# Will this change to a Trainium2 kernel pass its check?

The kernel runs 3 model parts in a row (fnetb, mingru, cerebras) on the 8 cores of one Trainium2 chip. It is written with Tile and Bass and kept as a source tree under src/, which a build step joins into one file. The check builds it, runs it in the instruction-level simulator with the race detector on, and compares the outputs with a reference. The source before the change passes.

## The change

~~~diff
--- a/src/cerebras/heads.py
+++ b/src/cerebras/heads.py
@@ -1,7 +1,7 @@
 from concourse import mybir
 from src.common import ring
 from src.common.ready import nudge
-from src.common.tick import wait
+from src.common.tick import wait, waits
 from src.cerebras.config import K_BIAS, Q_BIAS
 A = mybir.AluOpType
 IDENTITY = mybir.ActivationFunctionType.Identity
@@ -9,6 +9,7 @@
     return ap.rearrange("p (b h) -> p h b", h=3)[:, i]
 def query_and_key(core, ready):
     c, mem, counts, order = core, core.mem, {}, list(ready)
+    waits(c.PE, c.second_read)
     for bank, n in ((2, "q"), (3, "k")):
         w = c.stream.use(*(f"c{n}{k}" for k in range(3)))
         for i in range(3):
--- a/src/mingru/blocks.py
+++ b/src/mingru/blocks.py
@@ -1,6 +1,6 @@
 from concourse import bass, mybir
 from src.common import sums
-from src.common.tick import wait
+from src.common.tick import wait, waits
 ADD = mybir.AluOpType.add
 def mark_own(core):
     c, own, ident = core, core.mem["own"], core.mem["ident"]
@@ -23,7 +23,7 @@
 def second(core):
     c, mem = core, core.mem
     wait(c.DVE, *c.links.pair[4].now)
-    wait(c.DVE, *c.second_sent)
+    waits(c.DVE, c.second_read)
     c.dve.by(c.DVE.tensor_tensor(mem["keep"][:], mem["send"][:], mem["recv4"][:], op=ADD))
     c.holds(c.dve, *c.names("keep", "send", "recv4"))
 
--- a/src/plan.py
+++ b/src/plan.py
@@ -28,8 +28,8 @@
     rows.insert(rows.index(down[3]), lambda: core.stream.keep(DEEP))
     deep, shallow = (lambda: core.stream.keep(DEEP)), (lambda: core.stream.keep(DEPTH))
     rows += [*gates[1:3], shallow, *gates[3:], *keys(2, 4), *y, *o, *keys(4, 7), deep, *gated[:2], *early(0, 2), *keys(7, 10), *gated[2:], shallow]
-    rows += [*gated_down, *early(2, 4), deep, *early(4, 8), *keys(10, 14), shallow, *keys(14, 16), *heads[:2], ("block sent",), *heads[2:3], ("rows sent",)]
-    rows += [*heads[3:6], *later(8, 12), *heads[6:], *later(12, 16), *dense[:4]]
+    rows += [*gated_down, *early(2, 4), deep, *early(4, 8), *keys(10, 14), shallow, *keys(14, 16), *later(8, 10), ("block sent",), *heads[:2], ("rows sent",)]
+    rows += [*heads[2:6], *later(10, 12), *heads[6:], *later(12, 16), *dense[:4]]
     rows += [("mixed",), lambda: core.stream.cut_at(SHORT), *dense[4:7], ("summed",), *dense[7:9], lambda: core.stream.cut_at(RUN), *dense[9:]]
     core.stream.list(rows)
 
--- a/src/schedule.py
+++ b/src/schedule.py
@@ -126,29 +126,29 @@
     wait(c.ACT, *c.rows_sent)
     ready = turn_over(c, 2, summed, mingru.EPS, False, mem["xt0"], mingru.MLP_GAIN, keep=mem["keep"], idle=16, function=F.Silu)
     counts = gated.up(c, mem["xt0"], ready)
+    preload(c, F.Sqrt)
     c.stream.pump()
     sums.send(c, 3, blocks.product(c, 0, counts), s=0)
     c.marks["block sent"] = c.sum_sent
     c.stream.pump()
-    second = blocks.product(c, 1, counts)
-    c.keys.flip("adadada")
-    return second
-def hand_over(c, second):
+    c.keys.flip("adadadada")
+    return counts
+def hand_over(c, counts):
     summed = sums.receive(c, 3)
     rows = c.mem["rows"]
     a, d = sums.copy(c, 0, rows, [n for _, n in summed])
+    c.second = blocks.product(c, 1, counts)
     wait(c.POOL, *c.links.cast.now)
     wait(c.POOL, c.act, a)
     wait(c.POOL, c.dve, d)
     of = lambda t, r: t[64 * (r % 2) : 64 * (r % 2) + 64]
     c.marks["rows sent"] = c.pool, c.links.fan_out(c.links.rows, c.mem["row_in"][:], lambda r: of(rows[:], r))
     c.stream.pump()
-    counted = norm.stats(c, [rows[:, 0:384], rows[:, 384:768]], cerebras.EPS, True, [(c.act, a), (c.dve, d)])
-    wait(c.POOL, *counted[0])
+    counted = norm.stats(c, [rows[:, 0:384], rows[:, 384:768]], cerebras.EPS, True, [(c.act, a), (c.dve, d)], quick=True)
+    wait(c.POOL, *counted[1])
     stat = c.mem["stat"][:, 0:4]
     v = c.links.fan_out(c.links.stats, c.mem["stat_in"][:, 0:4], lambda r: of(stat, r), (c.links.rows, c.links.stats))
     x_slice, row_in = c.mem["x_slice"], c.mem["row_in"]
-    c.second_sent = c.dve, sums.send(c, 4, second)[1]
     c.sliced = c.links.swap(c.links.slices, lambda h: x_slice[64 * h : 64 * h + 64, :], lambda r: row_in[:, 192 * (r % 4) : 192 * (r % 4) + 192])
     c.holds(c.pool, *c.names("rows", "row_in", "x_slice", "stat", "stat_in"))
     c.holds(c.dve, rows)
@@ -156,10 +156,12 @@
 def attention(c, arrived):
     mem = c.mem
     c.stream.pump()
-    c.keys.flip("aaaaaaaddad")
+    c.keys.flip("adadadada")
     assert c.keys.n == BANKS
     c.stream.pump()
     normalized = intake.normalize(c, arrived)
+    a, d = sums.send(c, 4, c.second)
+    c.second_read = [(c.act, a), (c.dve, d)]
     warm(c, 24)
     ready = intake.flip(c, normalized)
     warm(c, 6)
~~~

## Review

The change moves the second product, the second send, and rows of the weight stream in src/schedule.py and src/plan.py. What do lines 100 to 179 of src/schedule.py show about the order of calls around hand_over and attention?

~~~text
$ cat -n src/schedule.py | sed -n '100,179p'
100	    c.holds(c.dve, mem["keep"])
101	    c.holds(c.act, mem["keep"])
102	    preload(c, F.Sigmoid)
103	    gates.forget_and_feed(c, mem["xt1"], 0, ready[0])
104	    begun = sides.begin(c, mem["xt1"])
105	    gates.forget_and_feed(c, mem["xt1"], 1, ready[1])
106	    joined = carry.join(c, scan.ends(c))
107	    sided = sides.end(c, mem["xt1"], begun)
108	    carry.exchange(c, joined)
109	    c.stream.pump()
110	    c.late = Late(c.ACT, c.rank_on_act)
111	    prepared = trail.prepare(c, sided)
112	    c.keys.flip("aaaaaaaa")
113	    received = carry.receive(c)
114	    c.keys.flip("aaaaa")
115	    counts = trail.trail(c, carry.combine(c, received), prepared)
116	    c.stream.pump()
117	    product = lambda s: out.product(c, s, "go", 6, lambda f: (c.dve, counts[s, f]), "out_bias")
118	    sums.send(c, 2, product(1))
119	    preload(c, F.Sqrt)
120	    product(0)
121	def gated_part(c):
122	    mem = c.mem
123	    c.keys.flip("adada")
124	    summed = sums.receive(c, 2)
125	    c.stream.pump()
126	    wait(c.ACT, *c.rows_sent)
127	    ready = turn_over(c, 2, summed, mingru.EPS, False, mem["xt0"], mingru.MLP_GAIN, keep=mem["keep"], idle=16, function=F.Silu)
128	    counts = gated.up(c, mem["xt0"], ready)
129	    c.stream.pump()
130	    sums.send(c, 3, blocks.product(c, 0, counts), s=0)
131	    c.marks["block sent"] = c.sum_sent
132	    c.stream.pump()
133	    second = blocks.product(c, 1, counts)
134	    c.keys.flip("adadada")
135	    return second
136	def hand_over(c, second):
137	    summed = sums.receive(c, 3)
138	    rows = c.mem["rows"]
139	    a, d = sums.copy(c, 0, rows, [n for _, n in summed])
140	    wait(c.POOL, *c.links.cast.now)
141	    wait(c.POOL, c.act, a)
142	    wait(c.POOL, c.dve, d)
143	    of = lambda t, r: t[64 * (r % 2) : 64 * (r % 2) + 64]
144	    c.marks["rows sent"] = c.pool, c.links.fan_out(c.links.rows, c.mem["row_in"][:], lambda r: of(rows[:], r))
145	    c.stream.pump()
146	    counted = norm.stats(c, [rows[:, 0:384], rows[:, 384:768]], cerebras.EPS, True, [(c.act, a), (c.dve, d)])
147	    wait(c.POOL, *counted[0])
148	    stat = c.mem["stat"][:, 0:4]
149	    v = c.links.fan_out(c.links.stats, c.mem["stat_in"][:, 0:4], lambda r: of(stat, r), (c.links.rows, c.links.stats))
150	    x_slice, row_in = c.mem["x_slice"], c.mem["row_in"]
151	    c.second_sent = c.dve, sums.send(c, 4, second)[1]
152	    c.sliced = c.links.swap(c.links.slices, lambda h: x_slice[64 * h : 64 * h + 64, :], lambda r: row_in[:, 192 * (r % 4) : 192 * (r % 4) + 192])
153	    c.holds(c.pool, *c.names("rows", "row_in", "x_slice", "stat", "stat_in"))
154	    c.holds(c.dve, rows)
155	    return v
156	def attention(c, arrived):
157	    mem = c.mem
158	    c.stream.pump()
159	    c.keys.flip("aaaaaaaddad")
160	    assert c.keys.n == BANKS
161	    c.stream.pump()
162	    normalized = intake.normalize(c, arrived)
163	    warm(c, 24)
164	    ready = intake.flip(c, normalized)
165	    warm(c, 6)
166	    q, k = heads.query_and_key(c, ready)
167	    preload(c, F.Exp)
168	    multiplied = scores.multiply(c, q, k)
169	    blocks.second(c)
170	    scored = scores.cached(c, c.keys, q)
171	    new = scores.new(c, multiplied)
172	    c.stream.pump()
173	    d, a, spread = weights.rows(c, scored, new)
174	    v = heads.value(c)
175	    ready = weights.columns(c, d, a)
176	    mix.new(c, spread, v)
177	    mixed = mix.cached(c, ready)
178	    preload(c, F.Sqrt)
179	    mix.exchange(c, mixed)
~~~

Lines 130 to 152 of src/schedule.py show the second product made before flip and sent at line 151; the change makes it after sums.copy and sends it after intake.normalize. Which helpers do lines 1 to 80 name, with BANKS and preload?

~~~text
$ cat -n src/schedule.py | sed -n '1,80p'
1	from concourse import mybir
2	from src import plan
3	from src.cerebras import config as cerebras, dense, finish as last, heads, intake, mix, out as output, prepare, scores, weights, widen
4	from src.cerebras.keys import BANKS, Keys
5	from src.common import consts, norm, sums
6	from src.common.arena import BF
7	from src.common.core import Core
8	from src.common.flip import flip
9	from src.common.held import Late, Places, slots
10	from src.common.ready import preload, spare, warm
11	from src.common.tick import wait
12	from src.fnetb import angles, columns, config as fnetb, down, finish, tables, tokens, up
13	from src.mingru import blocks, carry, config as mingru, gates, out, scan, sides, trail, up as gated
14	F = mybir.ActivationFunctionType
15	def run(tc, ins, outs):
16	    c = Core(tc, ins, outs)
17	    plan.place(c)
18	    plan.stream(c)
19	    c.turned, c.keys, c.pairs, c.scanned = [], Keys(c), 0, [0, 0]
20	    c.parts = [[c.nc.dram_tensor(f"gather{i}{n}", [256, 768], BF) for n in range(4)] for i in (0, 1)]
21	    c.third = c.nc.dram_tensor("gather2", [128, 1536], BF)
22	    with c.section("all layers"):
23	        fnet_layer(c)
24	        gates_part(c)
25	        attention(c, hand_over(c, gated_part(c)))
26	        dense_part(c)
27	    wide = lambda ap: ap.rearrange("(a b) d -> a (b d)", b=4)
28	    stores = [(wide(outs[i][256 * n : 256 * n + 256, :]), wide(part[:, :])) for i, parts in enumerate(c.parts) for n, part in enumerate(parts)]
29	    for some in (stores, [(outs[2][:, :], c.third[:, :])]):
30	        store(c, some)
31	def store(c, pairs):
32	    for arm in c.tc.SwitchCoreId([mybir.EngineType.SP], n=128):
33	        if arm.logical % 8 == 0:
34	            for out, source in pairs:
35	                c.SP.dma_start(out=out, in_=source)
36	def send_rows(c, i, mine):
37	    v = c.links.to_root(i, lambda r: c.parts[i][r // 2][128 * (r % 2) : 128 * (r % 2) + 128, :], mine)
38	    c.rows_sent = (c.pool, v)
39	    c.holds(c.pool, *c.names("keep", "rows"), *c.parts[i])
40	def fnet_layer(c):
41	    consts.load(c)
42	    tables.load(c)
43	    c.stream.pump()
44	    consts.build(c)
45	    c.slots = [slots(c.DVE, c.rank_on_dve), slots(c.ACT, c.rank_on_act)]
46	    c.places = Places(c.DVE, c.rank_on_dve)
47	    blocks.mark_own(c)
48	    c.owned = c.dve.now
49	    warm(c, 36)
50	    c.links.greet(c.table[5].now)
51	    spare(c)
52	    angles.turn(c, 0)
53	    angles.turn(c, 1)
54	    for k in range(8):
55	        if k + 2 < 8:
56	            angles.turn(c, k + 2)
57	        tokens.add(c, k)
58	    ready = tokens.evacuate(c)
59	    sums.send(c, 0, columns.product(c, 1, ready))
60	    columns.product(c, 0, ready)
61	    c.columns.build(0)
62	    preload(c, F.Sqrt)
63	    summed = sums.receive(c, 0)
64	    c.stream.pump()
65	    xt = c.mem["xt0"]
66	    ready = turn_over(c, 0, summed, fnetb.EPS, True, xt, fnetb.GAIN, fnetb.BIAS, idle=12, function=F.Gelu_apprx_tanh)
67	    hid = up.up(c, xt, ready, lambda: (tables.spread_rows(c), prepare.build(c)))
68	    c.stream.pump()
69	    sums.send(c, 1, down.product(c, 1, xt, hid[1]))
70	    preload(c, F.Sqrt)
71	    c.columns.build(1)
72	    gates.biases(c)
73	    down.product(c, 0, xt, hid[0])
74	def turn_over(c, e, ready, eps, centred, xt, gain, bias=None, keep=None, idle=0, function=None):
75	    pieces = norm.halves(c)
76	    counted = norm.stats(c, pieces, eps, centred, ready, keep, quick=True)
77	    warm(c, idle)
78	    if centred:
79	        d, a = norm.scale(c, pieces, centred, counted)
80	        flipped = flip(c, xt, [(c.dve, d), (c.act, a)], c.mem["rows"], c.mem["ident"], gain, bias)
~~~

The same lines name sums.send and sums.receive, line 139 names sums.copy, and the imports place sums under src/common. What does sums.py show about banks, the send tile and waits, for both copy and send?

~~~text
$ cat -n src/common/sums.py | sed -n '1,60p'
1	from src.common.tick import wait
2	def product(core, s, terms):
3	    c, counts = core, []
4	    for h in (0, 1):
5	        for i, (lhsT, rhs, ready) in enumerate(terms):
6	            if ready:
7	                wait(c.PE, *ready)
8	            ins = c.PE.matmul(c.bank[2 * s + h][:, 0:384], lhsT=lhsT, rhs=rhs(h), start=i == 0, stop=i == len(terms) - 1)
9	        counts.append(c.pe.by(ins))
10	    c.holds(c.pe, c.bank[2 * s], c.bank[2 * s + 1])
11	    return counts
12	def copy(core, s, out, counts):
13	    c = core
14	    wait(c.ACT, c.pe, counts[0])
15	    a = c.act.by(c.ACT.copy(out[:, 0:384], c.bank[2 * s][:, 0:384]))
16	    wait(c.DVE, c.pe, counts[1])
17	    d = c.dve.by(c.DVE.tensor_copy(out[:, 384:768], c.bank[2 * s + 1][:, 0:384]))
18	    c.holds(c.act, out, c.bank[2 * s])
19	    c.holds(c.dve, out, c.bank[2 * s + 1])
20	    return a, d
21	def send(core, e, counts, s=1):
22	    c, out, into = core, core.mem["send"], core.mem[f"recv{e}"]
23	    for eng in (c.ACT, c.DVE):
24	        wait(eng, *c.links.sent.now)
25	    a, d = copy(c, s, out, counts)
26	    wait(c.POOL, c.act, a)
27	    wait(c.POOL, c.dve, d)
28	    c.sum_sent = c.pool, c.links.to_pair(c.links.pair[e], c.links.sent, into[:], out[:])
29	    c.holds(c.pool, into, out)
30	    return a, d
31	def receive(core, e):
32	    c, counts, came = core, [], core.mem[f"recv{e}"]
33	    wait(c.PE, *c.links.pair[e].now)
34	    for h in (0, 1):
35	        ins = c.PE.matmul(c.bank[h][:, 0:384], lhsT=c.mem["ident"][:], rhs=came[:, 384 * h : 384 * h + 384], start=False, stop=True, skip_group_check=True)
36	        counts.append((c.pe, c.pe.by(ins)))
37	    c.holds(c.pe, came, c.mem["ident"], c.bank[0], c.bank[1])
38	    return counts
39	def share(core, e, xt, ready):
40	    c = core
41	    for tick, n in ready:
42	        wait(c.POOL, tick, n)
43	    c.links.to_pair(c.links.shared[e], c.links.lent, xt[:, 1], xt[:, 0])
44	    c.holds(c.pool, xt)
45	    return [ready, [c.links.shared[e].now]]
~~~

sums.send waits links.sent and, with its default s=1, copies banks 2 and 3. The diff shows blocks.second as the old reader of second_sent. What PSUM banks, sources and holds does src/mingru/blocks.py use, and what does blocks.second read?

~~~text
$ cat -n src/mingru/blocks.py | sed -n '1,50p'
1	from concourse import bass, mybir
2	from src.common import sums
3	from src.common.tick import wait
4	ADD = mybir.AluOpType.add
5	def mark_own(core):
6	    c, own, ident = core, core.mem["own"], core.mem["ident"]
7	    v = c.dve.by(c.DVE.memset(own[:], 0.0))
8	    wait(c.DVE, c.dve, v)
9	    c.dve.by(c.DVE.tensor_copy(own[:].rearrange("p b t -> p (b t)")[:, bass.ds(c.slots[0][0], 128)], ident[:]))
10	    c.holds(c.dve, own, ident)
11	def product(core, b, counts):
12	    c, mem = core, core.mem
13	    w, terms = c.stream.use(*(f"md{k}" for k in range(4))), []
14	    for f in range(8):
15	        rhs = lambda h, f=f: w[f // 2][:, f % 2, 384 * h : 384 * h + 384]
16	        terms.append((mem["hidden"][:, f, 128 * b : 128 * b + 128], rhs, (c.dve, counts[f // 2, 1])))
17	    terms.append((mem["own"][:, b, :], lambda h: mem["keep"][:, 384 * h : 384 * h + 384], c.owned))
18	    done = sums.product(c, b, terms)
19	    c.holds(c.pe, *c.names("hidden", "own", "keep"))
20	    if b:
21	        c.stream.free(*(f"md{k}" for k in range(4)))
22	    return done
23	def second(core):
24	    c, mem = core, core.mem
25	    wait(c.DVE, *c.links.pair[4].now)
26	    wait(c.DVE, *c.second_sent)
27	    c.dve.by(c.DVE.tensor_tensor(mem["keep"][:], mem["send"][:], mem["recv4"][:], op=ADD))
28	    c.holds(c.dve, *c.names("keep", "send", "recv4"))
~~~

blocks.product frees md only for b equal 1. The diff shows the row list of src/plan.py around the marks "block sent" and "rows sent". What row lists and depths does src/plan.py set, so that stream order can be followed?

~~~text
$ cat -n src/plan.py | sed -n '1,80p'
1	from src.cerebras import config as cerebras_config
2	from src.cerebras import plan as cerebras
3	from src.common import columns, consts, shared
4	from src.common.stream import DEEP, DEPTH, RUN, SHORT
5	from src.common.tick import wait
6	from src.fnetb import config as fnetb_config
7	from src.fnetb import plan as fnetb
8	from src.mingru import config as mingru_config
9	from src.mingru import plan as mingru
10	def place(core):
11	    for table in (consts.PLAN, columns.PLAN, shared.PLAN, fnetb.TENSORS, mingru.TENSORS, cerebras.TENSORS):
12	        core.mem.plan(table)
13	    core.columns.list(core.early, fnetb_config.COLUMNS)
14	    core.columns.list(core.small, mingru_config.COLUMNS + cerebras_config.COLUMNS)
15	def stream(core):
16	    ins, values = core.ins, core.mem["values"]
17	    keys = lambda first, last: cerebras.keys(ins, first, last)
18	    early = lambda a, b: cerebras.values(ins, values, a, b, "values, first half")
19	    later = lambda a, b: cerebras.values(ins, values, a, b, "values, second half")
20	    first = (("gain_row", "fnetb_g_b0"), ("bias_row", "fnetb_b_b0"), ("down_bias", "fnetb_b_m0down"))
21	    last = (("out_bias", "mingru_b_o"), ("v_bias", "cerebras_b_v"), ("o_bias", "cerebras_b_o"), ("end_bias", "cerebras_b_down"))
22	    early_rows = core.columns.loads(0) + [lambda v=v: consts.put(core, core.early, *v) for v in first]
23	    small = core.columns.loads(1) + [lambda v=v: consts.put(core, core.last, *v) for v in last]
24	    tables, up, down, gates, sides = fnetb.tables(ins), fnetb.up(ins), fnetb.down(ins), mingru.gates(ins), mingru.sides(ins)
25	    gated, gated_down, heads, dense = mingru.up(ins), mingru.down(ins), cerebras.heads(ins), cerebras.dense(ins)
26	    first, y, o = [*up, *down, *keys(0, 2), *gates[:1]], sides[:3], sides[3:]
27	    rows = [lambda: wait(core.SP, *core.table[2].now), *tables, *early_rows, *(row for pair in zip(first, small) for row in pair), *first[len(small) :]]
28	    rows.insert(rows.index(down[3]), lambda: core.stream.keep(DEEP))
29	    deep, shallow = (lambda: core.stream.keep(DEEP)), (lambda: core.stream.keep(DEPTH))
30	    rows += [*gates[1:3], shallow, *gates[3:], *keys(2, 4), *y, *o, *keys(4, 7), deep, *gated[:2], *early(0, 2), *keys(7, 10), *gated[2:], shallow]
31	    rows += [*gated_down, *early(2, 4), deep, *early(4, 8), *keys(10, 14), shallow, *keys(14, 16), *heads[:2], ("block sent",), *heads[2:3], ("rows sent",)]
32	    rows += [*heads[3:6], *later(8, 12), *heads[6:], *later(12, 16), *dense[:4]]
33	    rows += [("mixed",), lambda: core.stream.cut_at(SHORT), *dense[4:7], ("summed",), *dense[7:9], lambda: core.stream.cut_at(RUN), *dense[9:]]
34	    core.stream.list(rows)
~~~

src/plan.py takes its depths from src/common/stream.py and gives the later values the key of the second half. What does the stream do with a mark, and with a row whose place is not yet free?

~~~text
$ cat -n src/common/stream.py | sed -n '1,80p'
1	from src.common.arena import REGION
2	from src.common.tick import Tick, wait, waits
3	UNIT, UNITS, DEPTH, DEEP = 1536, REGION["ring"][1] // 1536, 6, 9
4	RUN, SHORT = 1536, 512
5	PART = 2048
6	def cut(out, source, most):
7	    shape = out.shape
8	    n, d = (1, shape[1]) if len(shape) == 2 else shape[1:]
9	    run = most if 2 * d > most else None
10	    if len(shape) == 2:
11	        k = -(-2 * d // PART)
12	        return [(out[:, i * d // k : (i + 1) * d // k], source[:, i * d // k : (i + 1) * d // k], run) for i in range(k)]
13	    if run:
14	        return [(out[:, i, :], source[:, i, :], run) for i in range(n)]
15	    step = -(-n // -(-2 * n * d // PART))
16	    return [(out[:, i : min(i + step, n), :], source[:, i : min(i + step, n), :], None) for i in range(0, n, step)]
17	class Load:
18	    def __init__(self, name, source, shape, units, at):
19	        self.name, self.source, self.shape, self.units, self.at = name, source, shape, units, at
20	        self.tensor, self.landed, self.freed = None, [], None
21	class Stream:
22	    def __init__(self, core):
23	        self.core, self.ticks = core, [Tick(core.tc, f"load{i}") for i in range(DEEP)]
24	        self.rows, self.loads, self.by_name, self.next, self.head, self.issued = [], [], {}, 0, 0, 0
25	        self.flown, self.run, self.depth = [], RUN, DEPTH
26	        self.placed = {}
27	    def list(self, rows):
28	        for row in rows:
29	            if callable(row) or len(row) != 4:
30	                self.rows.append(row)
31	                continue
32	            name, source, shape, units = row
33	            if self.head % UNITS + units > UNITS:
34	                self.head += UNITS - self.head % UNITS
35	            load = Load(name, source, shape, units, self.head)
36	            self.head += units
37	            self.rows.append(load)
38	            self.loads.append(load)
39	            self.by_name[name] = load
40	    def cut_at(self, run):
41	        self.run = run
42	    def keep(self, depth):
43	        self.depth = depth
44	    def pump(self):
45	        while self.next < len(self.rows) and self.write(self.rows[self.next]):
46	            self.next += 1
47	    def write(self, row):
48	        c = self.core
49	        if isinstance(row, Load):
50	            return self.ring_load(row)
51	        if callable(row):
52	            row()
53	            return True
54	        if len(row) == 1:
55	            if row[0] in c.marks:
56	                wait(c.SP, *c.marks[row[0]])
57	            return row[0] in c.marks
58	        if row[4] not in c.free:
59	            return False
60	        self.placed[row[0]] = self.fly(row[3], row[1], row[2], c.free[row[4]])
61	        return True
62	    def fly(self, out, source, tensor, free):
63	        c, raised = self.core, []
64	        for to, piece, run in cut(out, source, self.run):
65	            tick = self.ticks[len(self.flown) % DEEP]
66	            if len(self.flown) >= self.depth:
67	                wait(c.SP, *self.flown[-self.depth])
68	            waits(c.SP, free)
69	            self.flown.append((tick, tick.by(c.SP.dma_start(out=to, in_=piece, max_dma_last_dim=run), 16)))
70	            raised.append(self.flown[-1])
71	            c.holds(tick, tensor)
72	        return raised
73	    def ring_load(self, load):
74	        c, i = self.core, self.issued
75	        over = [x for x in self.loads[:i] if x.at < load.at + load.units - UNITS and x.at + x.units > load.at - UNITS]
76	        if any(x.freed is None for x in over):
77	            return False
78	        load.tensor = c.mem.place(load.name, "ring", load.at % UNITS * UNIT, load.shape)
79	        load.landed = self.fly(load.tensor[:], load.source, load.tensor, [(c.pe, max(x.freed for x in over))] if over else [])
80	        self.issued += 1
~~~

Hazards named: PSUM banks 2 and 3 stay live until later; keep is read later; md ring slots free later; values load earlier; queue order on POOL, SP and PE; quick statistics. The hand_over lines now leave intake.normalize to run ahead of the send. What does src/cerebras/intake.py read and write, on which engines and banks?

~~~text
$ cat -n src/cerebras/intake.py | sed -n '1,60p'
1	from src.common import norm
2	from src.common.flip import gained
3	from src.common.tick import wait
4	from src.cerebras.config import BIAS, GAIN
5	def normalize(core, arrived):
6	    c, x = core, core.mem["row_in"]
7	    for eng in (c.DVE, c.ACT):
8	        wait(eng, c.pool, arrived)
9	    counts = norm.scale(c, [x[:, 0:512], x[:, 512:768]], True, [(c.pool, arrived)] * 2, of="_in")
10	    c.holds(c.dve, x)
11	    c.holds(c.act, x)
12	    return counts
13	def flip(core, counts):
14	    c, mem, ready = core, core.mem, {}
15	    wait(c.PE, c.dve, counts[0])
16	    wait(c.PE, c.act, counts[1])
17	    flipped = []
18	    for h in (0, 1):
19	        for i in range(3):
20	            at = 128 * (3 * h + i)
21	            ins = c.PE.matmul(c.bank[h][:, 64 * i : 64 * i + 64], lhsT=mem["rows_in"][:, at : at + 128], rhs=mem["ident"][0:64, 0:64], start=True, stop=True)
22	        flipped.append(c.pe.by(ins))
23	    for h, eng, tick in ((0, c.DVE, c.dve), (1, c.ACT, c.act)):
24	        wait(eng, c.pe, flipped[h])
25	        for i in range(3):
26	            for j in (3 * h + i, 6 + 3 * h + i):
27	                ins = gained(c, h, mem["h_t"][:, j, :], c.bank[h][:, 64 * i : 64 * i + 64], c.columns.col(GAIN, j), c.columns.col(BIAS, j))
28	                ready[j] = (tick, tick.by(ins))
29	        c.holds(tick, mem["h_t"], c.bank[h], mem["cols"])
30	    c.holds(c.pe, *c.names("rows_in", "ident"), c.bank[0], c.bank[1])
31	    return {j: ready[j] for i in range(3) for j in (i, 6 + i, 3 + i, 9 + i)}
~~~

Keys.flip has one letter per bank and its letters choose engines, likely a for ACT and d for DVE. What does src/cerebras/keys.py show about PSUM banks, stream rows, counts and releases?

~~~text
$ cat -n src/cerebras/keys.py | sed -n '1,60p'
1	from src.common import ring
2	from src.common.tick import wait
3	BANKS = 48
4	class Keys:
5	    def __init__(self, core):
6	        self.core, self.n = core, 0
7	    def flip(self, engines):
8	        c = self.core
9	        out = c.mem["flipped_keys"][:]
10	        for letter in engines:
11	            i, part = divmod(self.n, 3)
12	            w, at = c.stream.use(f"key{i}"), 4 + self.n % 4
13	            bank = ring.take(c, at)
14	            for s in range(4):
15	                to = bank[:].rearrange("p (f s n) -> p s f n", f=4, s=4)[:, s]
16	                ins = c.PE.matmul(to, lhsT=w[:, part, 128 * s : 128 * s + 128], rhs=c.mem["ident"][:].rearrange("p (f n) -> p f n", f=4), start=True, stop=True)
17	            v = c.pe.by(ins)
18	            c.holds(c.pe, bank, c.mem["ident"], c.stream.by_name[f"key{i}"].tensor)
19	            if part == 2:
20	                c.stream.free(f"key{i}")
21	            eng, tick = (c.ACT, c.act) if letter == "a" else (c.DVE, c.dve)
22	            wait(eng, c.pe, v)
23	            piece = out[:, 4 * self.n : 4 * self.n + 4, :].rearrange("p f s -> p (f s)")
24	            tick.by(eng.copy(piece, bank[:]) if letter == "a" else eng.tensor_copy(piece, bank[:]))
25	            ring.done(c, at, tick)
26	            c.holds(tick, c.mem["flipped_keys"])
27	            self.n += 1
~~~

The change passes quick=True and waits counted[1] in place of counted[0]. What do stats, aggregate and quick_root in src/common/norm.py return, on which engine, and which count covers stat columns 0 to 3?

~~~text
$ cat -n src/common/norm.py | sed -n '1,80p'
1	from concourse import mybir
2	from src.common.consts import EPS
3	from src.common.rsqrt import rsqrt
4	from src.common.tick import wait
5	A = mybir.AluOpType
6	IDENTITY, SQRT = mybir.ActivationFunctionType.Identity, mybir.ActivationFunctionType.Sqrt
7	def halves(core):
8	    return [core.bank[h][:, 0:384] for h in (0, 1)]
9	def stats(core, pieces, eps, centred, ready=(), keep=None, of="", quick=False):
10	    c, raw = core, core.mem["raw" + of]
11	    for i in (0, 1):
12	        if ready:
13	            wait(c.DVE, *ready[i])
14	        if keep is not None:
15	            if i:
16	                wait(c.DVE, c.act, a)
17	            wait(c.ACT, *((c.dve, v) if i else ready[1]))
18	            a = c.act.by(c.ACT.copy(keep[:, 384 * (1 - i) : 384 * (1 - i) + 384], pieces[1 - i]))
19	        v = c.dve.by(c.DVE.bn_stats(raw[:, 6 * i : 6 * i + 6], pieces[i]))
20	    if keep is not None:
21	        c.holds(c.act, keep)
22	        c.kept = a
23	    wait(c.DVE, c.dve, v)
24	    c.holds(c.dve, raw)
25	    return aggregate(c, raw[:], eps, centred, of, quick)
26	def aggregate(core, raw, eps, centred, of="", quick=False):
27	    c, st = core, core.mem["stat" + of]
28	    v = c.dve.by(c.DVE.bn_aggr(st[:, 0:2], raw))
29	    wait(c.DVE, c.dve, v)
30	    if not centred:
31	        v = c.dve.by(c.DVE.scalar_tensor_tensor(st[:, 1:2], st[:, 0:1], st[:, 0:1], st[:, 1:2], op0=A.mult, op1=A.add))
32	        wait(c.DVE, c.dve, v)
33	    if quick:
34	        return quick_root(c, v, eps, centred, of)
35	    v = rsqrt(c, st[:, 1:2], eps, st)
36	    if centred:
37	        wait(c.DVE, c.dve, v)
38	        v = c.dve.by(c.DVE.tensor_scalar(st[:, 3:4], st[:, 0:1], st[:, 2:3], -1.0, op0=A.mult, op1=A.mult))
39	    c.holds(c.dve, st)
40	    return (c.dve, v), (c.dve, v)
41	def quick_root(core, v, eps, centred, of=""):
42	    c, st, i = core, core.mem["stat" + of], EPS.index(eps)
43	    wait(c.ACT, c.dve, v)
44	    a = c.act.by(c.ACT.activation(st[:, 4:5], st[:, 1:2], SQRT, bias=c.mem["eps"][:, i : i + 1], scale=1.0))
45	    wait(c.DVE, c.act, a)
46	    v = n = c.dve.by(c.DVE.reciprocal(st[:, 2:3], st[:, 4:5]))
47	    if centred:
48	        wait(c.DVE, c.dve, v)
49	        n = c.dve.by(c.DVE.tensor_scalar(st[:, 3:4], st[:, 0:1], st[:, 2:3], -1.0, op0=A.mult, op1=A.mult))
50	    c.holds(c.dve, st)
51	    c.holds(c.act, st, c.mem["eps"])
52	    return (c.dve, v), (c.dve, n)
53	def on_dve(core, out, piece, centred, of=""):
54	    c, st = core, core.mem["stat" + of]
55	    if centred:
56	        return c.dve.by(c.DVE.tensor_scalar(out, piece, st[:, 0:1], st[:, 2:3], op0=A.subtract, op1=A.mult))
57	    return c.dve.by(c.DVE.tensor_scalar(out, piece, st[:, 2:3], None, op0=A.mult))
58	def on_act(core, out, piece, centred, of=""):
59	    c, st = core, core.mem["stat" + of]
60	    return c.act.by(c.ACT.activation(out, piece, IDENTITY, bias=st[:, 3:4] if centred else 0.0, scale=st[:, 2:3]))
61	def diagonal(core, ready):
62	    c, st, diag = core, core.mem["stat"], core.mem["diag"]
63	    wait(c.DVE, *ready[0])
64	    v = c.dve.by(c.DVE.tensor_scalar(diag[:], c.mem["ident"][:], st[:, 2:3], None, op0=A.mult))
65	    c.holds(c.dve, st, diag, c.mem["ident"])
66	    return v
67	def scale(core, pieces, centred, ready, of=""):
68	    c, st, rows, n = core, core.mem["stat" + of], core.mem["rows" + of], pieces[0].shape[1]
69	    wait(c.ACT, *ready[1])
70	    wait(c.DVE, *ready[0])
71	    wait(c.DVE, c.act, c.kept)
72	    a = on_act(c, rows[:, n:768], pieces[1], centred, of)
73	    d = on_dve(c, rows[:, 0:n], pieces[0], centred, of)
74	    c.holds(c.dve, st, rows)
75	    c.holds(c.act, st, rows)
76	    return d, a
~~~

norm.py lines 44 to 52 show quick_root writing stat columns 2, 3, 4 with counted[1] on DVE covering column 3. The intake lines show flip writing banks 0 and 1 and normalize touching no bank; warm is called between the new send and query_and_key, preload after query_and_key. Which bank and tile do warm, preload and spare in src/common/ready.py touch?

~~~text
$ cat -n src/common/ready.py | sed -n '1,50p'
1	from src.common import ring
2	def warm(core, n):
3	    ident, out = core.mem["ident"][:], ring.take(core, 4 + core.keys.n % 4)[:].rearrange("p (f n) -> p f n", f=4)
4	    for _ in range(n // 4):
5	        core.PE.matmul(out, lhsT=ident, rhs=ident.unsqueeze(1).broadcast_to([128, 4, 128]), start=True, stop=True)
6	def nudge(core):
7	    ident = core.mem["ident"][:]
8	    core.PE.matmul(ring.take(core, 7)[:, 0:128], lhsT=ident, rhs=ident, start=True, stop=True)
9	def spare(core):
10	    core.dve.by(core.DVE.memset(core.mem["spare"][:], 0.0))
11	    core.holds(core.dve, core.mem["spare"])
12	def preload(core, function):
13	    c, spare = core, core.mem["spare"]
14	    c.act.by(c.ACT.activation(spare[:, 1:2], spare[:, 0:1], function))
15	    c.holds(c.act, spare)
~~~

warm writes banks 4 to 7 through ring.take. The intake lines show h_t filled per chunk; query_and_key gains a wait ahead of banks 2 and 3. What do the head products write, and how is value ordered, in src/cerebras/heads.py?

~~~text
$ cat -n src/cerebras/heads.py | sed -n '1,60p'
1	from concourse import mybir
2	from src.common import ring
3	from src.common.ready import nudge
4	from src.common.tick import wait
5	from src.cerebras.config import K_BIAS, Q_BIAS
6	A = mybir.AluOpType
7	IDENTITY = mybir.ActivationFunctionType.Identity
8	def of_head(ap, i):
9	    return ap.rearrange("p (b h) -> p h b", h=3)[:, i]
10	def query_and_key(core, ready):
11	    c, mem, counts, order = core, core.mem, {}, list(ready)
12	    for bank, n in ((2, "q"), (3, "k")):
13	        w = c.stream.use(*(f"c{n}{k}" for k in range(3)))
14	        for i in range(3):
15	            for k in order:
16	                wait(c.PE, *ready[k])
17	                lhsT, first, last = w[k // 4][:, k % 4, 128 * i : 128 * i + 128], k == order[0], k == order[-1]
18	                ins = c.PE.matmul(c.bank[bank][:, 64 * i : 64 * i + 64], lhsT=lhsT, rhs=mem["h_t"][:, k, :], start=first, stop=last)
19	                if bank + i == 2 and not last:
20	                    nudge(c)
21	        counts[n] = c.pe.by(ins)
22	        c.stream.free(*(f"c{n}{k}" for k in range(3)))
23	    wait(c.ACT, c.pe, counts["q"])
24	    wait(c.DVE, c.pe, counts["k"])
25	    for i in range(3):
26	        at = slice(64 * i, 64 * i + 64)
27	        a = c.ACT.activation(of_head(mem["q_t"][:], i), c.bank[2][:, at], IDENTITY, bias=c.columns.col(Q_BIAS, i), scale=1.0)
28	        d = c.DVE.tensor_scalar(of_head(mem["k_t"][:], i), c.bank[3][:, at], c.columns.col(K_BIAS, i), None, op0=A.add)
29	    c.act.by(a)
30	    c.dve.by(d)
31	    c.holds(c.pe, mem["h_t"], c.bank[2], c.bank[3])
32	    c.holds(c.act, mem["q_t"], mem["cols"], c.bank[2])
33	    c.holds(c.dve, mem["k_t"], mem["cols"], c.bank[3])
34	    return c.act.n, c.dve.n
35	def value(core):
36	    c, mem, out = core, core.mem, ring.take(core, 4)[0:64, 0:384]
37	    w = c.stream.use(*(f"cv{k}" for k in range(3)))
38	    wait(c.PE, *c.last.now)
39	    c.PE.matmul(out, lhsT=mem["ones"][:, 0:64], rhs=mem["v_bias"][:], start=True, stop=False)
40	    for k in range(12):
41	        ins = c.PE.matmul(out, lhsT=mem["h_t"][:, k, :], rhs=w[k // 4][:, k % 4, :], start=False, stop=k == 11)
42	    v = c.pe.by(ins)
43	    c.stream.free(*(f"cv{k}" for k in range(3)))
44	    wait(c.ACT, c.pe, v)
45	    c.act.by(c.ACT.copy(mem["new_v"][:], out))
46	    ring.done(c, 4, c.act)
47	    c.holds(c.pe, *c.names("h_t", "ones", "v_bias"), c.bank[4])
48	    c.holds(c.act, mem["new_v"])
49	    return c.act.n
~~~

heads.py writes banks 2 and 3 behind the new wait. The stream lines show a value row waiting the list in c.free; the release of the second half is likely set near the trail or out product. What do the lines of src/mingru/trail.py show about the last reads and any release?

~~~text
$ cat -n src/mingru/trail.py | sed -n '1,50p'
1	from concourse import mybir
2	from src.common.tick import wait
3	A = mybir.AluOpType
4	def prepare(core, sided):
5	    c, mem, V = core, core.mem, core.DVE
6	    wait(V, c.act, sided)
7	    for f in range(6):
8	        for name in ("product", "state"):
9	            t = mem[name][:, f, :]
10	            v = c.dve.by(V.tensor_tensor(t, t, mem["side"][:, f, :], op=A.mult))
11	    c.holds(c.dve, *c.names("product", "state", "side"))
12	    return v
13	def trail(core, carried, prepared):
14	    c, mem, V = core, core.mem, core.DVE
15	    wait(V, c.dve, max(carried, prepared))
16	    counts = {}
17	    for s in (1, 0):
18	        at = slice(128 * s, 128 * s + 128)
19	        for f in range(6):
20	            ins = V.scalar_tensor_tensor(mem["hidden"][:, f, at], mem["product"][:, f, at], mem["carry"][:, s, f : f + 1], mem["state"][:, f, at], op0=A.mult, op1=A.add)
21	            counts[s, f] = c.dve.by(ins)
22	    c.holds(c.dve, *c.names("product", "state", "carry", "hidden"))
23	    c.free["values, second half"] = [c.dve.now]
24	    return counts
~~~

trail.py line 23 releases the late half on DVE after its last read of state. scores.py and dense.py were not read. Does the changed kernel finish with the reference's outputs?

## Verdict

1. The change makes product 1 after the rows copy, sends it after intake.normalize, moves values 8 and 9 earlier, and uses quick statistics.
2. Banks 2 and 3 weigh most: product 1 now stays there until the later send. From product 1 to the head products, keys (before the send) and warm (after it) use banks 4 to 7 (keys.py 12, ready.py 3), and intake.flip, after the send, banks 0 and 1. heads.py line 18 overwrites 2 and 3, but PE now waits for both copies; closed.
3. blocks.second overwrites keep after second_read, whose copies wait for product 1; closed.
4. Values 8 and 9 load earlier; trail.py 23 releases the second half after its last DVE read of state, and stream.py 68 waits; closed.
5. Queues: ring order is unchanged, ring_load and marks wait for work already emitted. No cycle found.
6. quick_root writes columns 2 and 3; counted[1] covers column 3; closed.

Forecast: passes.

## The check

~~~text
tile_stack_fnetb_mingru_cerebras.py: 52 modules, 1792 lines
Relative error of output 0 in the simulator: 3.646e-03
Relative error of output 1 in the simulator: 6.559e-03
Relative error of output 2 in the simulator: 7.588e-03
1 passed
~~~

## What the pass rests on

The check passed with one pass and relative errors from 3.646e-03 to 7.588e-03. The wait ahead of banks 2 and 3 in heads.py is the candidate for the guard. Does gained in src/common/flip.py make either engine wait on the other, which could order the ACT copy of bank 2 anyway?

~~~text
$ grep -rnE . src/common/flip.py
1:from concourse import mybir
2:from src.common.tick import wait, waits
3:A = mybir.AluOpType
4:IDENTITY = mybir.ActivationFunctionType.Identity
5:def gained(core, act, out, piece, gain, bias):
6:    if act:
7:        return core.ACT.activation(out, piece, IDENTITY, bias=bias if bias is not None else 0.0, scale=gain)
8:    if bias is None:
9:        return core.DVE.tensor_scalar(out, piece, gain, None, op0=A.mult)
10:    return core.DVE.tensor_scalar(out, piece, gain, bias, op0=A.mult, op1=A.add)
11:def flip(core, xt, ready, rows, by, gain, bias=None):
12:    c, split, flipped = core, 3 if bias else 4, []
13:    waits(c.PE, ready)
14:    for h, chunks in ((0, range(split)), (1, range(split, 6))):
15:        for i, j in enumerate(chunks):
16:            ins = c.PE.matmul(c.bank[h][:, 128 * i : 128 * i + 128], lhsT=rows[:, 128 * j : 128 * j + 128], rhs=by[:], start=True, stop=True)
17:        flipped.append(c.pe.by(ins))
18:    c.holds(c.pe, rows, by)
19:    for h, eng, tick in ((0, c.DVE, c.dve), (1, c.ACT, c.act)):
20:        wait(eng, c.pe, flipped[h])
21:        wait(eng, *c.links.lent.now)
22:        if not (h or bias):
23:            piece, gains = c.bank[0][:].rearrange("p (j t) -> p j t", j=4), c.columns.span(gain, 0, 4)
24:            ins = c.DVE.tensor_tensor(xt[:, 0, 0:4, :], piece, gains.unsqueeze(2).broadcast_to([128, 4, 128]), op=A.mult)
25:        else:
26:            for i, j in enumerate(range(split, 6) if h else range(split)):
27:                ins = gained(c, h, xt[:, 0, j, :], c.bank[h][:, 128 * i : 128 * i + 128], c.columns.col(gain, j), c.columns.col(bias, j) if bias else None)
28:        tick.by(ins)
29:        c.holds(tick, xt, c.bank[h], c.mem["cols"])
30:    return [c.dve.now, c.act.now]
~~~

heads.py lines 12 to 18 order bank 2 by ready[k] with chunks in the order 0, 6, 3, 9, 1, 7, 4, 10, 2, 8, 5, 11 of intake.flip line 31. Which lines of lib/concourse name RaceCondition, and do they show whether PSUM accesses are compared by order or by clock time?

~~~text
$ grep -rnE 'RaceCondition|race_detect|vector.?clock|happens.?before' lib/concourse
(library or docs, not printed)
~~~

Which exact lines begin query_and_key in the changed src/cerebras/heads.py?

~~~text
$ cat -n src/cerebras/heads.py | sed -n '1,24p'
1	from concourse import mybir
2	from src.common import ring
3	from src.common.ready import nudge
4	from src.common.tick import wait, waits
5	from src.cerebras.config import K_BIAS, Q_BIAS
6	A = mybir.AluOpType
7	IDENTITY = mybir.ActivationFunctionType.Identity
8	def of_head(ap, i):
9	    return ap.rearrange("p (b h) -> p h b", h=3)[:, i]
10	def query_and_key(core, ready):
11	    c, mem, counts, order = core, core.mem, {}, list(ready)
12	    waits(c.PE, c.second_read)
13	    for bank, n in ((2, "q"), (3, "k")):
14	        w = c.stream.use(*(f"c{n}{k}" for k in range(3)))
15	        for i in range(3):
16	            for k in order:
17	                wait(c.PE, *ready[k])
18	                lhsT, first, last = w[k // 4][:, k % 4, 128 * i : 128 * i + 128], k == order[0], k == order[-1]
19	                ins = c.PE.matmul(c.bank[bank][:, 64 * i : 64 * i + 64], lhsT=lhsT, rhs=mem["h_t"][:, k, :], start=first, stop=last)
20	                if bank + i == 2 and not last:
21	                    nudge(c)
22	        counts[n] = c.pe.by(ins)
23	        c.stream.free(*(f"c{n}{k}" for k in range(3)))
24	    wait(c.ACT, c.pe, counts["q"])
~~~

flip.py lines 5 to 10 show gained waiting on no engine, and the grep pointed, among others, to lib/concourse/race_detector.pyi without settling order against clock time. What do lines 1 to 75 of that file say of order, of PSUM and of its error names?

~~~text
$ cat -n lib/concourse/race_detector.pyi | sed -n '1,75p'
(library or docs, not printed)
~~~

The stub race_detector.pyi lines 41 to 50 showed RaceCondition and its subclass PsumBankConflict, one case of which is two engines' unordered accesses to the same 32-partition quadrant of a bank. intake.flip gives chunk 0 a DVE count, while the copy of bank 2 is on ACT. Does dropping the wait at heads.py line 12 leave that copy unordered with the first q matmul?

The wait at src/cerebras/heads.py line 12 keeps the q matmuls off bank 2 until the ACT copy in sums.send (src/common/sums.py line 15) has read product 1 there. Without it the first q matmul waits for chunk 0 of h_t, which intake.flip counts on DVE; PE's wait on ACT in intake.flip covers normalize, which precedes that copy. Nothing read then orders the ACT read of bank 2 before the PE write, so the race detector should report a data race on bank 2.

~~~diff
--- a/src/cerebras/heads.py
+++ b/src/cerebras/heads.py
@@ -9,7 +9,6 @@
     return ap.rearrange("p (b h) -> p h b", h=3)[:, i]
 def query_and_key(core, ready):
     c, mem, counts, order = core, core.mem, {}, list(ready)
-    waits(c.PE, c.second_read)
     for bank, n in ((2, "q"), (3, "k")):
         w = c.stream.use(*(f"c{n}{k}" for k in range(3)))
         for i in range(3):
~~~

The build should succeed and the run should end with a race detector error, PsumBankConflict or RaceCondition, naming bank2, between the ACT copy of sums.send and a PE matmul of query_and_key.

~~~text
tile_stack_fnetb_mingru_cerebras.py: 52 modules, 1791 lines
E   concourse.bass_interp.WorkerRaceCondition: Worker process crashed during simulation: 1 (exit code 1), 2 (exit code 1), 4 (exit code 1), 7 (exit code 1), 8 (exit code 1)
E   Worker 1 raised bass_rust.PsumBankConflict: PSUM bank conflict (core 0): PE WRITE(bank2) and the earlier Activation READ(bank2) both use PSUM bank 2, partitions 0-31, and nothing orders them: the earlier instruction is Activation instruction #142 and engine PE is only synchronized with Activation instructions through #141. Two engines may not access one 2048-byte PSUM bank within the same 32-partition quadrant at the same time, reads included and whether or not their bytes overlap (here partitions 0-127 on Activation and 0-127 on PE): the bank is one single-ported RAM per partition and the hardware does not arbitrate. On trn2 the NEFF runs to completion and NRT reports TRAINIUM_NC_ERROR_TYPE_PSUM_COLLISION (NRT_EXEC_COMPLETED_WITH_ERR, code 1004), a colliding read can return corrupted data and a colliding Activation or DVE write is mostly dropped; measured for every pairing of a PE write, an Activation read or write and a DVE read or write in one block, clean across quadrants and across banks. Order the two with a semaphore wait, or put them on different banks. (neuron-cc's sched
E   Prior Instruction I-6610 : ACT TensorCopy wait:S[sent]>=64 out=[dt.bfloat16@timed_kernel/send_105_set:[[768, 128], [1, 384]]] in=[dt.float32@bank2_set:[[512, 128], [1, 384]]]  update:S[act]++1 layer=timed_kernel
E   Current Instruction I-6910 :  PE Matmult wait:S[dve]>=139 out=[dt.float32@bank2_set:[[512, 128], [1, 64]]] in=[dt.bfloat16@timed_kernel/h_t_160_set:[[768, 128], [1, 64]], dt.bfloat16@timed_kernel/cq0_4885_set:[[1536, 128], [1, 128]]] start_tensor_calc=True stop_tensor_calc=False tile_size=(128, 128) tile_position=(0, 0)  layer=timed_kernel
E   Prior READ AP: PhysicalAccessPattern(ap=[[512, 128], [1, 384]], offset=0, dtype=dt.float32, dynamic_ap_info=None, memref='bank2', memsetref='bank2_set', shape_register=None, bass_ap=None)
E   Current WRITE AP: PhysicalAccessPattern(ap=[[512, 128], [1, 64]], offset=0, dtype=dt.float32, dynamic_ap_info=None, memref='bank2', memsetref='bank2_set', shape_register=None, bass_ap=None)
E   Prior Instruction Traceback:
E     File "test_sim_stack_fnetb_mingru_cerebras.py", line 1161, in test_tile_stack_fnetb_mingru_cerebras
E       _rtest()
E     File "test_sim_stack_fnetb_mingru_cerebras.py", line 867, in test_tile_stack_fnetb_mingru_cerebras
E       _ret = tile_stack_fnetb_mingru_cerebras_kernel(tc, ins, outs)
E     File "src/main.py:17, in tile_stack_fnetb_mingru_cerebras_kernel
E       schedule__run(tc, ins, outs)
E     File "src/schedule.py:25, in schedule__run
E       schedule__attention(c, schedule__hand_over(c, schedule__gated_part(c)))
E     File "src/schedule.py:163, in schedule__attention
E       a, d = common_sums__send(c, 4, c.second)
E     File "src/common/sums.py:25, in common_sums__send
E       a, d = common_sums__copy(c, s, out, counts)
E     File "src/common/sums.py:15, in common_sums__copy
E       a = c.act.by(c.ACT.copy(out[:, 0:384], c.bank[2 * s][:, 0:384]))
E   Current Instruction Traceback:
E     File "test_sim_stack_fnetb_mingru_cerebras.py", line 1161, in test_tile_stack_fnetb_mingru_cerebras
E       _rtest()
E     File "test_sim_stack_fnetb_mingru_cerebras.py", line 867, in test_tile_stack_fnetb_mingru_cerebras
E       _ret = tile_stack_fnetb_mingru_cerebras_kernel(tc, ins, outs)
E     File "src/main.py:17, in tile_stack_fnetb_mingru_cerebras_kernel
E       schedule__run(tc, ins, outs)
E     File "src/schedule.py:25, in schedule__run
E       schedule__attention(c, schedule__hand_over(c, schedule__gated_part(c)))
E     File "src/schedule.py:168, in schedule__attention
E       q, k = cerebras_heads__query_and_key(c, ready)
E     File "src/cerebras/heads.py:18, in cerebras_heads__query_and_key
E       ins = c.PE.matmul(c.bank[bank][:, 64 * i : 64 * i + 64], lhsT=lhsT, rhs=mem["h_t"][:, k, :], start=first, stop=last)
E   (The other workers' errors are in this exception's `raised`, and on stderr.)
1 failed
~~~

## Why

In the changed src/schedule.py, sums.send copies product 1 out of banks 2 and 3 after intake.normalize. The q and k matmuls in src/cerebras/heads.py then reuse those banks, and the added waits on c.second_read make PE wait for both copies. With that line removed, the run failed with PsumBankConflict: the PE write to bank2 waited on dve, while PE was synchronized with Activation only through #141 and the copy was #142. This bears out the ACT half on bank 2; no run isolates the DVE half, the other moves or the quick statistics. In both passing versions PE waited, before the first q matmul, on an act count reached no earlier than the bank 2 copy (previously normalize's, now the copy's own); in the failing one, its act waits reached only work before that copy.

Read before the verdict: src/schedule.py:100-179, src/schedule.py:1-80, src/common/sums.py:1-60, src/mingru/blocks.py:1-50, src/plan.py:1-80, src/common/stream.py:1-80, src/cerebras/intake.py:1-60, src/cerebras/keys.py:1-60, src/common/norm.py:1-80, src/common/ready.py:1-50, src/cerebras/heads.py:1-60, src/mingru/trail.py:1-50.
